# Will this change to a Trainium2 kernel pass its check?

The kernel runs 3 model parts in a row (tinyllama, hgrn, minicpm2) on the 8 cores of one Trainium2 chip. It is written with Tile and Bass and kept as a source tree under src/, which a build step joins into one file. The check builds it, runs it in the instruction-level simulator with the race detector on, and compares the outputs with a reference. The source before the change passes.

## The change

~~~diff
--- a/src/common/consts.py
+++ b/src/common/consts.py
@@ -9,7 +9,8 @@
     ("warm", 1024, FIRST, LAST),
     ("turn", 256, FIRST, "attn"),
     ("mask", 256, FIRST, "attn"),
-    ("landing", 8192, "up2", LAST, 2),
+    ("landingy0A", 8192, "up2", "qkv3"), ("landingy0B", 8192, "up2", "qkv3"),
+    ("landingy1A", 8192, "tail", LAST), ("landingy1B", 8192, "tail", LAST), ("landingy2", 6144, "tail", LAST),
     ("vec_rows", 256, FIRST, "qkv"),
     ("vec", 34 * 4, FIRST, LAST),
     ("tiny", 64, FIRST, LAST, 48),
@@ -42,8 +43,4 @@
     t = cx.tile("mask", [128, 128], BF16)
     nc.gpsimd.memset(t[:], 0.0)
     nc.gpsimd.affine_select(out=t[:], in_=t[:], compare_op=ALU.is_ge, fill=MASKED, base=0, pattern=[[-1, 128]], channel_multiplier=1)
-def landings(cx):
-    cx.live["landings"] = [cx.tile("landing", [128, 4096], BF16) for _ in range(2)]
-    for t in cx["landings"]:
-        cx.nc.gpsimd.memset(t[:], 0.0)
 
--- a/src/common/exchange.py
+++ b/src/common/exchange.py
@@ -3,69 +3,67 @@
 from src.common.ctx import F32
 GROUPS = [list(range(8))]
 ARMS = 256
-RING = 48
-LOOSE = 2
+SLOTS = 64
 ROWS = "R p f -> S p R f"
-TO_RANK0 = "rank0"
 class Exchange:
-    def __init__(self, cx, order):
-        self.cx, self.order, self.at, self.unread = cx, order, -1, {}
+    def __init__(self, cx, groups):
+        self.cx, self.groups, self.at, self.todo, self.unread = cx, groups, -1, [], {}
         self._open_next()
     def _open_next(self):
         self.at += 1
-        if self.at == len(self.order):
+        if self.at == len(self.groups):
             return
-        cx, (name, stream, tiles) = self.cx, self.order[self.at]
-        self._settle(stream)
-        if stream == TO_RANK0:
-            cx["landings"].reverse()
-            landing = [cx["landings"][0][:]]
-        else:
-            landing = [cx.tile(buffer, shape, dtype, chunk)[:] for buffer, chunk, shape, dtype in tiles]
-        slots = RING if self.at == 0 else 4 if len(tiles) > 1 else 2
-        self.opening = cx.tc.collective(replica_groups=GROUPS, shared_outs=landing, sems=slots, stream=stream, alternate_barrier_sems=stream == TO_RANK0)
+        cx, group = self.cx, self.groups[self.at]
+        self.todo = [name for name, _ in group]
+        self._settle()
+        landing = [cx.tile(buffer, shape, dtype, chunk)[:] for _, tiles in group for buffer, chunk, shape, dtype in tiles]
+        slots = SLOTS if self.at == 0 else 2 * len(landing)
+        self.opening = cx.tc.collective(replica_groups=GROUPS, shared_outs=landing, sems=slots, stream=f"group{self.at % 2}")
         self.cc = self.opening.__enter__()
         self.free = list(self.cc.sems)
-    def _close(self):
-        self.opening.__exit__(None, None, None)
-        self._open_next()
-    def _settle(self, stream):
-        old = list(self.unread)[:-LOOSE] if len(self.unread) > LOOSE else []
-        for key in [*old, *(k for k in self.unread if k[0] == stream)]:
-            if key in self.unread:
-                cc, slot, count, sources = self.unread.pop(key)
-                cc.wait_inc(slot, count, acquire_for_writing=sources, block_collective=True)
+        for name in self.todo:
+            if "landing" + name in cx.live:
+                cx.nc.vector.memset(cx["landing" + name][:], 0.0)
+    def _sent(self, name):
+        assert self.todo.pop(0) == name, name
+        if not self.todo:
+            self.opening.__exit__(None, None, None)
+            self._open_next()
+    def _settle(self, loose=2):
+        for key in list(self.unread)[: max(len(self.unread) - loose, 0)]:
+            cc, slot, count, sources = self.unread.pop(key)
+            cc.wait_inc(slot, count, acquire_for_writing=sources, block_collective=True)
     def finish(self):
-        for key in list(self.unread):
-            self._settle(key[0])
+        self._settle(0)
     def send(self, name, parts, form="repeat", last=True):
-        assert self.order[self.at][0] == name, (self.order[self.at], name)
+        assert self.todo[0] == name, (self.todo, name)
+        self._settle(6)
         cc, arrived, read = self.cc, self.free.pop(), self.free.pop()
         total = 0
         for dst, src, pattern in parts:
             total += cc.remote_dma_broadcast_einops(dst, src, remote_sem=arrived, local_sem=read, **{form: pattern})
         cc.wait_inc(arrived, total, acquire=[dst for dst, _, _ in parts])
         count = len(parts) * self.cx.nc.gpsimd.remote_dma_broadcast_local_sem_inc
-        self.unread[self.order[self.at][1], name, last] = (cc, read, count, [src for _, src, _ in parts])
+        self.unread[name, last] = (cc, read, count, [src for _, src, _ in parts])
         if last:
-            self._close()
+            self._sent(name)
     def send_192(self, name, full, half, sent_full, sent_half):
         self.send(name, [(full, sent_full, ROWS), (half[0:64, 1:9], sent_half, ROWS), (half[64:128, 0:8], sent_half, ROWS)])
     def send_words(self, name, dst, src):
         self.send(name, [(dst[:].bitcast(F32), src[:].bitcast(F32), ROWS)])
     def send_to_rank0(self, name, shape, src):
-        assert self.order[self.at][0] == name, (self.order[self.at], name)
-        cx, cc = self.cx, self.cc
+        assert self.todo[0] == name, (self.todo, name)
+        cx, cc, arrived = self.cx, self.cc, self.free.pop()
         rows, width = shape
-        dst = cx["landings"][0][:rows, : 8 * width].rearrange("p (r f) -> p r f", r=8)
+        dst = cx["landing" + name][:rows, : 8 * width].rearrange("p (r f) -> p r f", r=8)
         for arm in cx.tc.SwitchCoreId([mybir.EngineType.Pool], n=ARMS):
             rank = arm.logical % 8
             peer = _route(arm, rank, 0)
-            cc.remote_dma(dst[:, rank], src, remote_sem=cc.sems[0], pid=peer.peer_pid, routing_id=peer.peer_routing_id, dma_engine_mask=peer.peer_dma_mask)
+            cc.remote_dma(dst[:, rank], src, remote_sem=arrived, pid=peer.peer_pid, routing_id=peer.peer_routing_id, dma_engine_mask=peer.peer_dma_mask)
             if rank == 0:
                 engines = sum(bin(_route(arm, r, 0).peer_dma_mask).count("1") for r in range(8))
-                cc.wait_inc(cc.sems[0], engines, acquire=[dst])
-        self._close()
+                cc.wait_inc(arrived, engines, acquire=[dst])
+        self._sent(name)
         return dst
 def _route(arm, sender, receiver):
     return get_cc_xor_peer_info(arm.logical - arm.logical % 8 + sender, sender ^ receiver, node_id_4=arm.node_id_4)
--- a/src/hgrn/plan.py
+++ b/src/hgrn/plan.py
@@ -8,9 +8,9 @@
     ("keep", 768, "gatesA", "gatesB", 4), ("leave", 768, "gatesA", "gatesB", 2), ("feed", 768, "gatesA", "gatesB", 4),
     ("lift2", 768, "gatesA", "gatesB", 2), ("side2", 384, "gatesA", "gatesB", 4), ("trail", 768, "gatesA", "gatesB", 4),
     ("z", 384, "gatesA", "tail", 4), ("z_full", 3072, "upB", "proj2B"), ("z_half", 3456, "upB", "proj2B"),
-    ("xn2", 1536, "downB", "proj3", 2), ("xg2", 768, "downB", "qkv3", 2), ("xg2_all", 6144, "gatesA", "proj3", 2),
+    ("xn2", 1536, "downB", "proj3", 2), ("xg2", 768, "downB", "qkv3", 2), ("xg2_allA", 6144, "gatesA", "proj3"), ("xg2_allB", 6144, "up2", "proj3"),
     ("row4", 768, "mid", "proj3", 2), ("hid2", 1536, "mid", "proj3", 3),
-    ("part2", 6144, "up2", "up3", 2), ("recv2", 6144, "gatesB", "proj3", 2),
+    ("part2", 6144, "up2", "up3", 2), ("recv2A", 6144, "up2", "proj3"), ("recv2T", 768, "tail", "proj3"), ("recv2D", 5376, "tail", "proj3"),
     ("y1", 1536, "up2", "fin3"), ("x3", 100, "tail", "mix"), ("x3_all", 832, "tail", "qkv3"),
 ]
 def rows_192(name):
@@ -32,13 +32,11 @@
 def _half(c):
     every = [128, 8, 2 * c.n]
     return {
-        "z": ("z" + c.name, c.name, [("z_full", c.name, [128, 8, c.n], BF16), ("z_half", c.name, [128, 9, c.n], BF16)]),
-        "xg2": ("xg2" + c.name, c.name, [("xg2_all", c.name, every, BF16), ("sums_all", "xg2" + c.name, [8, c.n], F32)]),
-        "y1": ("y1" + c.name, "rank0", []),
+        "z": [("z_full", c.name, [128, 8, c.n], BF16), ("z_half", c.name, [128, 9, c.n], BF16)],
+        "xg2": [("xg2_all", c.name, every, BF16), ("sums_all", "xg2" + c.name, [8, c.n], F32)],
+        "y1": [("landing", "y1" + c.name, [128, 4096], BF16)],
     }
-def _part(c, stream):
-    return ("part2" + c.name, stream, [("recv2", c.name, [128, 8, 2 * c.n], BF16)])
-EXCHANGES = {name + c.name: item for c in (A, B) for name, item in _half(c).items()}
-EXCHANGES |= {"part2A": _part(A, "A"), "part2T": _part(TAIL, "T"), "part2D": _part(BODY, "B")}
-EXCHANGES["x3"] = ("x3", "T", [("x3_all", "", [128, 8, 50], BF16)])
+EXCHANGES = {name + c.name: tiles for c in (A, B) for name, tiles in _half(c).items()}
+EXCHANGES |= {"part2" + c.name: [("recv2", c.name, [128, 8, 2 * c.n], BF16)] for c in (A, TAIL, BODY)}
+EXCHANGES["x3"] = [("x3_all", "", [128, 8, 50], BF16)]
 
--- a/src/minicpm2/plan.py
+++ b/src/minicpm2/plan.py
@@ -9,8 +9,8 @@
     ("qz", 1880, "up2", "scores"), ("own3", 48, "up2", "mix"), ("spread3", 48, "mix", "mix"),
     ("p3", 1284, "scores", "mix"), ("pT3", 720, "mix", "mix"), ("p_new", 144, "up2", "mix"),
     ("m4", 768, "mix", "mix"), ("mA", 48, "mix", "fin3"), ("mB", 48, "mix", "fin3"),
-    ("m_full", 384, "tail", "proj3"), ("m_half", 432, "tail", "proj3"),
-    ("xn3", 192, "proj3", "proj3"), ("sq3", 96, "proj3", "proj3"), ("x4", 100, "proj3", "fin3"), ("x4_all", 832, "qkv3", "fin3"),
+    ("m_full", 384, "tail", "proj3"), ("m_half", 448, "tail", "proj3"),
+    ("xn3", 192, "proj3", "proj3"), ("sq3", 96, "proj3", "proj3"), ("x4", 100, "proj3", "fin3"), ("x4_all", 832, "tail", "fin3"),
     ("h4", KT * 24 * 2, "up3", "up3"), ("side3", 960, "up3", "up3"), ("hid3", 960, "up3", "up3"), ("hidT3", 192, "up3", "up3"),
     ("part3", 768, "up3", "fin3"), ("y2", 768, "fin3", "fin3"),
 ]
@@ -30,12 +30,12 @@
     Load("wq3", "up2", "qkv3", by_ktiles(KT, 320, 12, lambda ins: [(at, ins["minicpm2_w_" + x]) for at, x in ((0, "q"), (192, "k"), (256, "v"))])),
     Load("v_past", "gatesB", "mix", _past("minicpm2_v_past")),
     Load("wp3", "upA", "proj3", rows_192("minicpm2_w_o_own")),
-    Load("wgu3", "qkv3", "up3", by_ktiles(KT, 960, 3, lambda ins: [(0, ins["minicpm2_w_gate"]), (480, ins["minicpm2_w_up"])])),
+    Load("wgu3", "scores", "up3", by_ktiles(KT, 960, 3, lambda ins: [(0, ins["minicpm2_w_gate"]), (480, ins["minicpm2_w_up"])])),
     Load("wd3", "mix", "up3", [([120, 4, 1536], _down)]),
 ]
 EXCHANGES = {
-    "m": ("m", "T", [("m_full", "", [128, 8, SEQS], BF16), ("m_half", "", [128, 9, SEQS], BF16)]),
-    "x4": ("x4", "T", [("x4_all", "", [128, 8, 50], BF16)]),
-    "y2": ("y2", "rank0", []),
+    "m": [("m_full", "", [128, 8, SEQS], BF16), ("m_half", "", [128, 9, SEQS], BF16)],
+    "x4": [("x4_all", "", [128, 8, 50], BF16)],
+    "y2": [("landing", "y2", [128, 8 * 384], BF16)],
 }
 
--- a/src/schedule.py
+++ b/src/schedule.py
@@ -11,9 +11,9 @@
 LOADS = p1.LOADS + p2.LOADS + p3.LOADS
 BUFFERS = consts.BUFFERS + p1.BUFFERS + p2.BUFFERS + p3.BUFFERS + [b for load in LOADS for b in load.buffers()]
 EXCHANGES = p1.EXCHANGES | p2.EXCHANGES | p3.EXCHANGES
-ORDER = (
-    "mixA", "mixB", "xg1A", "xg1B", "part1A", "y0gA", "zA", "xg2A", "part1B", "y0gB", "zB", "part2A", "xg2B",
-    "y0A", "part2T", "y0B", "x3", "m", "part2D", "y1A", "x4", "y1B", "y2",
+GROUPS = (
+    ("mixA", "mixB", "xg1A", "xg1B"), ("part1A",), ("y0gA",), ("zA",), ("xg2A", "part1B"), ("y0gB",), ("zB",),
+    ("part2A", "xg2B", "y0A", "y0B"), ("part2T", "x3", "m", "part2D", "y1A", "x4", "y1B", "y2"),
 )
 ORDERED = {getattr(mybir.EngineType, e) for e in ("PE", "Activation", "DVE", "Pool", "SP")}
 ANY = tuple(range(7))
@@ -37,18 +37,18 @@
     inputs.load(cx)
     inputs.load_small(cx)
     vectors.load(cx)
-    cx.stream.feed("wo1", "wgu1")
-    cx.exchange = Exchange(cx, [EXCHANGES[name] for name in ORDER])
+    cx.stream.feed("wo1", "wgu1", "wd1")
+    cx.exchange = Exchange(cx, [[(name, EXCHANGES[name]) for name in group] for group in GROUPS])
 def tinyllama(cx):
     qkv1.run(cx)
     consts.build(cx)
+    attention.run(cx, {1: lambda: attention.send(cx, A), 2: lambda: attention.send(cx, B)})
     vectors.turn(cx)
     gates.prepare(cx)
-    attention.run(cx, {1: lambda: attention.send(cx, A), 2: lambda: attention.send(cx, B)})
     go(project1.run(cx, A, 0), project1.run(cx, B, 1))
     up, scale = mlp1.up_by_rows(cx, A), mlp1.row(cx, A)
     cx.stream.hold(some(up, 1))
-    cx.stream.feed("wd1", "wg2", "wp2", "k_past", "wd2", "wp3")
+    cx.stream.feed("wg2", "wp2", "k_past", "wd2", "wp3")
     some(up, 6)
     some(scale, 1)
     some(up, 3)
@@ -92,7 +92,6 @@
     cx.stream.hold(some(gated, 1))
     cx.stream.feed("v_past")
     go(gated, scan.run(cx, B))
-    consts.landings(cx)
     qkv3.prepare(cx)
     go(up, mlp2.down(cx, A, ANY))
     projected = project2.run(cx, B, 6)
@@ -103,7 +102,7 @@
     go(projected, turning)
     tail, scale = mlp2.up(cx, TAIL, B, ANY, early=True), mlp2.row(cx, B)
     some(tail, 1)
-    go(scale, finish1.store(cx, A, 6), tail, mlp2.down(cx, TAIL, ANY), finish1.store(cx, B, 5))
+    go(scale, finish1.store(cx, A, 6), finish1.store(cx, B, 5), tail, mlp2.down(cx, TAIL, ANY))
 def minicpm2(cx):
     body = (unit for stage in (mlp2.up(cx, BODY, B, (0, 1, 2)), mlp2.down(cx, BODY, (0, 1, 2))) for unit in stage)
     go(finish2.reduce(cx, A, A, 6))
@@ -111,10 +110,10 @@
     go(finish2.reduce(cx, TAIL, B, 6))
     some(body, 1)
     asking = qkv3.run(cx)
-    cx.stream.hold(some(asking, 1))
-    cx.stream.feed("wgu3")
+    some(asking, 1)
     some(body, 1)
     go(asking)
+    cx.stream.feed("wgu3")
     scored = scores.run(cx)
     some(scored, 1)
     some(body, 1)
--- a/src/tinyllama/attention.py
+++ b/src/tinyllama/attention.py
@@ -1,55 +1,54 @@
-from src.common import matmul, softmax, transpose
+from src.common import softmax, transpose
 from src.common.ctx import BF16, F32
 from src.common.exchange import ROWS
 from src.tinyllama import qkv
 from src.tinyllama.config import HEADS, TT
-LAG_NORM, LAG_FLIP, LAG_MIX = 1, 2, 4
+LAG_FLIP, LAG_MIX = 1, 2
 def run(cx, after):
-    items = [(t, head) for t in range(TT) for head in range(HEADS)]
-    cx.live["mix_banks"] = [None] * (HEADS // 2)
+    items = [(t, pair) for t in range(TT) for pair in range(HEADS // 2)]
+    cx.live["mix_banks"] = [cx.bank([128, 384], F32, (4 + pair,)) for pair in range(HEADS // 2)]
     p, pT = {}, {}
+    qkv.tile(cx, 0)
     for n in range(len(items) + LAG_MIX):
         if n < len(items):
-            t, head = items[n]
-            if n == 0:
-                qkv.tile(cx, 0)
-            p[n] = _weights(cx, t, head)
-            matmul.keep_warm(cx, 512 if t < 2 else 256, 7)
-            if head == 1 and t + 1 < TT:
+            t, pair = items[n]
+            p[n] = _weights(cx, t, pair)
+            if pair == 0 and t + 1 < TT:
                 qkv.tile(cx, t + 1)
-        if 0 <= n - LAG_NORM < len(items):
-            weights, total = p[n - LAG_NORM]
-            softmax.normalise(cx, weights, total)
         if 0 <= n - LAG_FLIP < len(items):
-            pT[n - LAG_FLIP] = _flip(cx, p.pop(n - LAG_FLIP)[0], *items[n - LAG_FLIP])
+            pT[n - LAG_FLIP] = [_flip(cx, weights, total, items[n - LAG_FLIP][0]) for weights, total in p.pop(n - LAG_FLIP)]
         if 0 <= n - LAG_MIX:
-            t, head = items[n - LAG_MIX]
-            _mix(cx, pT.pop(n - LAG_MIX), t, head)
-            if head == HEADS - 1 and t in after:
+            t, pair = items[n - LAG_MIX]
+            _mix(cx, pT.pop(n - LAG_MIX), t, pair)
+            if pair == HEADS // 2 - 1 and t in after:
                 after[t]()
-def _weights(cx, t, head):
-    nc, at, keys = cx.nc, (head % 2) * 64, (t + 1) * 128
-    ps = cx.bank([128, keys], F32, (0, 1, 6))
-    q, k = cx["qT"][at : at + 64, head // 2, t * 128 : keys], cx["kT"][at : at + 64, :keys]
-    nc.tensor.matmul(ps[:], lhsT=q, rhs=k, start=True, stop=False)
-    nc.tensor.matmul(ps[:, t * 128 :], lhsT=cx["ident"][:], rhs=cx["mask"][:], start=False, stop=True)
-    p = cx.tile("p", [128, keys], BF16)
-    return p[:], softmax.exponents(cx, ps[:], p[:])
-def _flip(cx, p, t, head):
+def _weights(cx, t, pair):
+    nc, keys, out = cx.nc, (t + 1) * 128, []
+    banks = [cx.bank([128, keys], F32, (0, 1, 6)) for _ in range(2)]
+    for side, ps in enumerate(banks):
+        at = side * 64
+        q, k = cx["qT"][at : at + 64, pair, t * 128 : keys], cx["kT"][at : at + 64, :keys]
+        nc.tensor.matmul(ps[:], lhsT=q, rhs=k, start=True, stop=False)
+    for ps in banks:
+        nc.tensor.matmul(ps[:, t * 128 :], lhsT=cx["ident"][:], rhs=cx["mask"][:], start=False, stop=True)
+    for ps in banks:
+        p = cx.tile("p", [128, keys], BF16)
+        out.append((p[:], softmax.exponents(cx, ps[:], p[:])))
+    return out
+def _flip(cx, p, total, t):
     nc = cx.nc
+    softmax.normalise(cx, p, total)
     ps = cx.bank([128, t + 1, 128], BF16, (2, 3))
     for j in range(t + 1):
         transpose.to_bank(cx, ps[:, j, :], [(0, p[:, j * 128 : j * 128 + 128])])
     pT = cx.tile("pT", [128, t + 1, 128], BF16)
     nc.scalar.copy(pT[:], ps[:])
     return pT
-def _mix(cx, pT, t, head):
-    if t == 0 and head % 2 == 0:
-        cx["mix_banks"][head // 2] = cx.bank([128, 384], F32, (4 + head // 2,))
-    at = (head % 2) * 64
-    out = cx["mix_banks"][head // 2][at : at + 64, t * 128 : t * 128 + 128]
-    for j in range(t + 1):
-        cx.nc.tensor.matmul(out, lhsT=cx["v"][:, j, :], rhs=pT[:, j, :], start=j == 0, stop=j == t)
+def _mix(cx, both, t, pair):
+    for side, pT in enumerate(both):
+        out = cx["mix_banks"][pair][side * 64 : side * 64 + 64, t * 128 : t * 128 + 128]
+        for j in range(t + 1):
+            cx.nc.tensor.matmul(out, lhsT=cx["v"][:, j, :], rhs=pT[:, j, :], start=j == 0, stop=j == t)
 def send(cx, chunk):
     nc = cx.nc
     mixT = cx.tile("mixT", [128, 2, chunk.n], BF16)
--- a/src/tinyllama/plan.py
+++ b/src/tinyllama/plan.py
@@ -10,9 +10,9 @@
     ("qT", 1536, "qkv", "attn"), ("kT", 768, "qkv", "attn"), ("v", 384, "qkv", "attn"),
     ("p", 768, "attn", "attn", 5), ("pT", 768, "attn", "attn", 6),
     ("mixT", 768, "attn", "upA", 2), ("mix_all", 6144, "in", "proj", 2),
-    ("xn1", 1536, "proj", "mid", 2), ("xg1", 768, "proj", "upB", 2), ("xg1_allA", 6144, "attn", "upA"), ("xg1_allB", 6144, "attn", "upB"),
+    ("xn1", 1536, "proj", "mid", 2), ("xg1", 768, "proj", "upB", 2), ("xg1_allA", 6144, "in", "upA"), ("xg1_allB", 6144, "in", "upB"),
     ("row2", 768, "upA", "upB", 2), ("hid1A", 2304, "upA", "upB"), ("hid1B", 2304, "upA", "downB"),
-    ("part1", 6144, "upA", "gatesB"), ("recv1", 6144, "proj", "mid"),
+    ("part1", 6144, "upA", "gatesB"), ("recv1A", 6144, "proj", "upB"), ("recv1B", 6144, "gatesA", "mid"),
     ("y0", 768, "upB", "tail", 2), ("y0g", 768, "upB", "up2", 2), ("y0g_all", 6144, "upA", "gatesB"),
 ]
 def _p_major(name, chunk):
@@ -33,7 +33,7 @@
     Load("wq", "in", "qkv", [([128, 4, 256], _p_major("tinyllama_w_q", 4)(k)) for k in range(0, KT, 4)]),
     Load("wo1", "in", "proj", by_ktiles(KT, 256, 8, lambda ins: [(0, ins["tinyllama_w_o"])])),
     Load("wgu1", "in", "upB", by_ktiles(KT, 2 * HIDDEN + 64, 2, lambda ins: [(0, ins["tinyllama_w_gate"]), (HIDDEN + 64, ins["tinyllama_w_up"])])),
-    Load("wd1", "upA", "downB", _down + [([128, 1, 2048], _down_last, _pad)]),
+    Load("wd1", "in", "downB", _down + [([128, 1, 2048], _down_last, _pad)]),
 ]
 def join_ends(cx, piece):
     t = cx.stream.arrived["wgu1"][piece]
@@ -41,11 +41,11 @@
 def _half(c):
     every = [128, 8, 2 * c.n]
     return {
-        "mix": ("mix" + c.name, c.name, [("mix_all", c.name, every, BF16)]),
-        "xg1": ("xg1" + c.name, c.name, [("xg1_all", c.name, every, BF16), ("sums_all", "xg1" + c.name, [8, c.n], F32)]),
-        "part1": ("part1" + c.name, c.name, [("recv1", c.name, every, BF16)]),
-        "y0g": ("y0g" + c.name, c.name, [("y0g_all", c.name, every, BF16), ("sums_all", "y0g" + c.name, [8, c.n], F32)]),
-        "y0": ("y0" + c.name, "rank0", []),
+        "mix": [("mix_all", c.name, every, BF16)],
+        "xg1": [("xg1_all", c.name, every, BF16), ("sums_all", "xg1" + c.name, [8, c.n], F32)],
+        "part1": [("recv1", c.name, every, BF16)],
+        "y0g": [("y0g_all", c.name, every, BF16), ("sums_all", "y0g" + c.name, [8, c.n], F32)],
+        "y0": [("landing", "y0" + c.name, [128, 4096], BF16)],
     }
-EXCHANGES = {name + c.name: item for c in (A, B) for name, item in _half(c).items()}
+EXCHANGES = {name + c.name: tiles for c in (A, B) for name, tiles in _half(c).items()}
 
--- a/src/tinyllama/qkv.py
+++ b/src/tinyllama/qkv.py
@@ -1,4 +1,4 @@
-from src.common import matmul, norm, transpose
+from src.common import norm, transpose
 from src.common.ctx import ALU, BF16, F32
 from src.tinyllama import inputs
 from src.tinyllama.config import D, KT, TT
@@ -13,12 +13,12 @@
     for k in range(KT):
         if k == 4:
             inputs.spread(cx)
+        if k == 11:
+            _tables(cx)
         for ps, w in zip(banks, weights):
             nc.tensor.matmul(ps[:], lhsT=w(k), rhs=cx["h1"][:, k, :], start=k == 0, stop=k == KT - 1)
-    matmul.keep_warm(cx, 4096, 0)
     kv, q0, q1 = banks
     raw_kv, raw_q = cx.tile("raw_kv", [128, 384], BF16), cx.tile("raw_q", [128, 2, 384], BF16)
-    _tables(cx)
     nc.scalar.mul(raw_kv[0:64], kv[0:64], 0.125)
     nc.vector.tensor_copy(raw_q[:, 0, :], q0[:])
     nc.scalar.copy(raw_q[:, 1, :], q1[:])
~~~

## Review

The diff replaces collectives by nine groups, moves landing tiles into single-use buffers and reorders attention. The first question is which files make up the source tree, so that the placement, exchange and scheduling code can be opened.

~~~text
$ wc -l src/*
    1 src/NAME
  206 src/build.py
   33 src/common/arena.py
    6 src/common/chunks.py
   48 src/common/consts.py
   28 src/common/ctx.py
   71 src/common/exchange.py
   19 src/common/glu.py
   13 src/common/matmul.py
   52 src/common/norm.py
   37 src/common/residual.py
   14 src/common/softmax.py
   59 src/common/stream.py
   16 src/common/timeline.py
    6 src/common/transpose.py
   31 src/common/vectors.py
    9 src/common/weave.py
   13 src/hgrn/config.py
   22 src/hgrn/finish.py
   41 src/hgrn/gates.py
   32 src/hgrn/mlp.py
   43 src/hgrn/plan.py
   17 src/hgrn/project.py
   16 src/hgrn/scan.py
    8 src/main.py
   14 src/minicpm2/cache.py
   16 src/minicpm2/config.py
   20 src/minicpm2/finish.py
   39 src/minicpm2/mix.py
   29 src/minicpm2/mlp.py
   40 src/minicpm2/plan.py
   22 src/minicpm2/project.py
   57 src/minicpm2/qkv.py
   13 src/minicpm2/scores.py
  131 src/schedule.py
   58 src/tinyllama/attention.py
   14 src/tinyllama/config.py
   15 src/tinyllama/finish.py
   48 src/tinyllama/inputs.py
   59 src/tinyllama/mlp.py
   50 src/tinyllama/plan.py
   26 src/tinyllama/project.py
   50 src/tinyllama/qkv.py
 1542 total
~~~

The diff alone does not show how buffers are placed in memory or when a buffer counts as live. What do the buffer list in src/common/consts.py and its build function look like before the change?

~~~text
$ cat -n src/common/consts.py | sed -n '1,60p'
1	from src.common.ctx import ALU, BF16, F32
2	from src.common.timeline import FIRST, LAST
3	MASKED = -(2.0**100)
4	BUFFERS = [
5	    ("ident", 256, FIRST, LAST),
6	    ("ident32", 512, FIRST, LAST),
7	    ("ones32", 512, FIRST, LAST),
8	    ("ones", 2, FIRST, LAST),
9	    ("warm", 1024, FIRST, LAST),
10	    ("turn", 256, FIRST, "attn"),
11	    ("mask", 256, FIRST, "attn"),
12	    ("landing", 8192, "up2", LAST, 2),
13	    ("vec_rows", 256, FIRST, "qkv"),
14	    ("vec", 34 * 4, FIRST, LAST),
15	    ("tiny", 64, FIRST, LAST, 48),
16	    ("sums", 768, "proj", "proj3", 3),
17	    ("sums_all", 768, "proj", "tail", 4),
18	    ("pre", 1536, "upA", "proj3", 3),
19	    ("side", 384, "upA", "proj3", 3),
20	    ("lift", 384, "upA", "proj3", 2),
21	    ("sq", 768, "proj", "tail", 2),
22	    ("y_own", 1024, "up2", LAST, 2),
23	]
24	def _diagonal(nc, t, value, base, columns):
25	    nc.gpsimd.affine_select(out=t, in_=t, compare_op=ALU.not_equal, fill=value, base=base, pattern=[[-1, columns]], channel_multiplier=1)
26	def identity(cx, name, dtype):
27	    t = cx.tile(name, [128, 128], dtype)
28	    cx.nc.gpsimd.memset(t[:], 0.0)
29	    _diagonal(cx.nc, t[:], 1.0, 0, 128)
30	def warm(cx):
31	    cx.nc.vector.memset(cx.tile("warm", [128, 512], BF16)[:], 0.0)
32	def build(cx):
33	    nc = cx.nc
34	    nc.vector.memset(cx.tile("ones32", [128, 128], F32)[:], 1.0)
35	    nc.vector.memset(cx.tile("ones", [128, 1], BF16)[:], 1.0)
36	    t = cx.tile("turn", [128, 128], BF16)
37	    nc.gpsimd.memset(t[:], 0.0)
38	    for block in range(4):
39	        up = block % 2 == 0
40	        _diagonal(nc, t[:, block * 32 : block * 32 + 32], -1.0 if up else 1.0, -32 * block + (-32 if up else 32), 32)
41	    nc.vector.memset(cx.tile("ones_row", [1, 192], BF16)[:], 1.0)
42	    t = cx.tile("mask", [128, 128], BF16)
43	    nc.gpsimd.memset(t[:], 0.0)
44	    nc.gpsimd.affine_select(out=t[:], in_=t[:], compare_op=ALU.is_ge, fill=MASKED, base=0, pattern=[[-1, 128]], channel_multiplier=1)
45	def landings(cx):
46	    cx.live["landings"] = [cx.tile("landing", [128, 4096], BF16) for _ in range(2)]
47	    for t in cx["landings"]:
48	        cx.nc.gpsimd.memset(t[:], 0.0)
~~~

The list shows sums_all starting at proj (consts.py line 17), but not how bytes are assigned. How does src/common/arena.py place buffers, and what happens if intervals do not fit or overlap?

~~~text
$ cat -n src/common/arena.py | sed -n '1,33p'
1	import random
2	from src.common.timeline import STAGE
3	LIMIT = 207 * 1024
4	ALIGN = 32
5	TRIES = 2000
6	def solve(buffers):
7	    rows = []
8	    for name, size, first, last, *slots in buffers:
9	        step, slots = -(-size // ALIGN) * ALIGN, slots[0] if slots else 1
10	        rows.append((step * slots, name, STAGE[first], STAGE[last], step, slots))
11	    assert len({r[1] for r in rows}) == len(rows), "two buffers share a name"
12	    tops = []
13	    for seed in range(TRIES):
14	        shuffle = random.Random(seed)
15	        weight = {r[1]: r[0] * (r[3] - r[2] + 2) * shuffle.uniform(0.4, 1.0) for r in rows}
16	        places, top = _place(sorted(rows, key=lambda r: (-weight[r[1]], r[1])))
17	        if top <= LIMIT:
18	            return places
19	        tops.append(top)
20	    raise AssertionError(f"no room: {min(tops)}; needed by stage {_needed(rows)}")
21	def _place(rows):
22	    placed, places = [], {}
23	    for total, name, first, last, step, slots in rows:
24	        at = 0
25	        for low, high in sorted((o, o + t) for o, t, f, l in placed if f <= last and first <= l):
26	            if at + total <= low:
27	                break
28	            at = max(at, high)
29	        placed.append((at, total, first, last))
30	        places[name] = (at, step, slots)
31	    return places, max(o + t for o, t, _, _ in placed)
32	def _needed(rows):
33	    return {stage: sum(r[0] for r in rows if r[2] <= n <= r[3]) for stage, n in STAGE.items()}
~~~

Arena answers: two buffers share bytes only if their inclusive stage intervals are disjoint, and an unsolved layout asserts. The arena lines left open how stage names map to numbers, which decides every lifetime in the changed lists. What is the order of stages in src/common/timeline.py?

~~~text
$ cat -n src/common/timeline.py | sed -n '1,16p'
1	NAMES = (
2	    "in", "qkv", "attn", "proj",
3	    "upA",
4	    "upB",
5	    "gatesA",
6	    "downB",
7	    "mid",
8	    "gatesB",
9	    "up2",
10	    "proj2B",
11	    "tail",
12	    "qkv3", "scores", "mix", "proj3",
13	    "up3", "fin3",
14	)
15	STAGE = {name: n for n, name in enumerate(NAMES)}
16	FIRST, LAST = NAMES[0], NAMES[-1]
~~~

The diff keeps the order of the sends except that y0B now comes before part2T, and the group order must match the program. What is the program order in src/schedule.py up to line 80?

~~~text
$ cat -n src/schedule.py | sed -n '1,80p'
1	from concourse import bass, mybir
2	from src.common import arena, consts, matmul, vectors
3	from src.common.chunks import A, B, BODY, TAIL
4	from src.common.ctx import BF16, F32, Ctx
5	from src.common.exchange import Exchange
6	from src.common.stream import Stream
7	from src.common.weave import run as go, some
8	from src.tinyllama import plan as p1, inputs, qkv as qkv1, attention, project as project1, mlp as mlp1, finish as finish1
9	from src.hgrn import plan as p2, gates, scan, project as project2, mlp as mlp2, finish as finish2
10	from src.minicpm2 import plan as p3, cache, qkv as qkv3, scores, mix, project as project3, mlp as mlp3, finish as finish3
11	LOADS = p1.LOADS + p2.LOADS + p3.LOADS
12	BUFFERS = consts.BUFFERS + p1.BUFFERS + p2.BUFFERS + p3.BUFFERS + [b for load in LOADS for b in load.buffers()]
13	EXCHANGES = p1.EXCHANGES | p2.EXCHANGES | p3.EXCHANGES
14	ORDER = (
15	    "mixA", "mixB", "xg1A", "xg1B", "part1A", "y0gA", "zA", "xg2A", "part1B", "y0gB", "zB", "part2A", "xg2B",
16	    "y0A", "part2T", "y0B", "x3", "m", "part2D", "y1A", "x4", "y1B", "y2",
17	)
18	ORDERED = {getattr(mybir.EngineType, e) for e in ("PE", "Activation", "DVE", "Pool", "SP")}
19	ANY = tuple(range(7))
20	def run(tc, ins, outs):
21	    places = arena.solve(BUFFERS)
22	    with tc.tile_pool(name="arena", bufs=1) as sbuf, tc.psum_pool(name="banks", bufs=1) as psum:
23	        cx = Ctx(tc, dict(ins), outs, sbuf, psum, places)
24	        owned = bass.ds((cx.pid % 6) * 256, 256)
25	        for name in ("hgrn_w_o", "minicpm2_w_o"):
26	            cx.ins[name + "_own"] = cx.ins[name][:, owned]
27	        cx.stream = Stream(cx, LOADS)
28	        with tc.manual_schedule(engines=ORDERED):
29	            start(cx)
30	            hgrn(cx, tinyllama(cx))
31	            minicpm2(cx)
32	            cx.exchange.finish()
33	def start(cx):
34	    consts.warm(cx)
35	    consts.identity(cx, "ident", BF16)
36	    consts.identity(cx, "ident32", F32)
37	    inputs.load(cx)
38	    inputs.load_small(cx)
39	    vectors.load(cx)
40	    cx.stream.feed("wo1", "wgu1")
41	    cx.exchange = Exchange(cx, [EXCHANGES[name] for name in ORDER])
42	def tinyllama(cx):
43	    qkv1.run(cx)
44	    consts.build(cx)
45	    vectors.turn(cx)
46	    gates.prepare(cx)
47	    attention.run(cx, {1: lambda: attention.send(cx, A), 2: lambda: attention.send(cx, B)})
48	    go(project1.run(cx, A, 0), project1.run(cx, B, 1))
49	    up, scale = mlp1.up_by_rows(cx, A), mlp1.row(cx, A)
50	    cx.stream.hold(some(up, 1))
51	    cx.stream.feed("wd1", "wg2", "wp2", "k_past", "wd2", "wp3")
52	    some(up, 6)
53	    some(scale, 1)
54	    some(up, 3)
55	    go(scale)
56	    some(up, 4)
57	    scale, down = mlp1.row(cx, B), mlp1.down(cx, A, ANY)
58	    some(scale, 1)
59	    go(up)
60	    up = mlp1.up(cx, B, early=True)
61	    some(up, 1)
62	    go(scale)
63	    some(up, 1)
64	    go(down)
65	    return up
66	def hgrn(cx, up):
67	    summed = finish1.reduce(cx, A, 6)
68	    some(up, 2)
69	    some(summed, 1)
70	    some(up, 1)
71	    go(summed)
72	    go(up)
73	    cx.stream.feed("wgu2", count=3)
74	    p2.join_ends(cx)
75	    go(gates.run(cx, A, (0, 1, 2, 3, 4)), scan.run(cx, A))
76	    down, projected = mlp1.down(cx, B, ANY), project2.run(cx, A, 6)
77	    some(down, 6)
78	    cx.stream.hold(some(projected, 1))
79	    cx.stream.feed("wgu2")
80	    some(down, 1)
~~~

Five engines run in program order (schedule.py lines 18 and 28), and the order up to line 80 matches the send names so far. The diff opens group 0 in start with sums_all declared from proj. vectors.turn now follows attention while vec_rows ends at qkv. Which tiles does vectors.turn read and write?

~~~text
$ cat -n src/common/vectors.py | sed -n '1,31p'
1	from concourse import bass
2	from src.common.ctx import BF16, F32
3	ROWS = {
4	    "tinyllama_g_m": 0, "hgrn_g_a": 2, "hgrn_g_m": 4, "hgrn_b_u": 6, "hgrn_b_f": 8, "minicpm2_g_a": 10, "minicpm2_g_m": 22,
5	}
6	COUNT = 34
7	OWNED = ("hgrn_g_a", "hgrn_g_m")
8	def load(cx):
9	    nc = cx.nc
10	    t = cx.tile("vec_rows", [COUNT, 128], BF16)
11	    nc.vector.memset(t[:], 0.0)
12	    for name, row in ROWS.items():
13	        v = cx.ins[name]
14	        v = v[bass.ds((cx.pid % 6) * 256, 256)] if name in OWNED else v[:]
15	        queue = nc.sync if name in OWNED else nc.scalar
16	        full = v.shape[0] // 128
17	        queue.dma_start(out=t[row : row + full, :], in_=v[: full * 128].rearrange("(r c) -> r c", c=128))
18	        if v.shape[0] % 128:
19	            queue.dma_start(out=t[row + full : row + full + 1, : v.shape[0] % 128], in_=v[full * 128 :].rearrange("(r c) -> r c", r=1))
20	    b = cx.tile("bias_o", [1, 256], BF16)
21	    nc.sync.dma_start(out=b[:], in_=cx.ins["hgrn_b_o"][bass.ds((cx.pid % 6) * 256, 256)].unsqueeze(0))
22	def turn(cx):
23	    nc, t = cx.nc, cx["vec_rows"]
24	    ps = cx.bank([128, COUNT], BF16, (7,))
25	    nc.tensor.transpose(ps[:], t[:], cx["ident"][:COUNT, :COUNT])
26	    nc.vector.tensor_copy(cx.tile("vec", [128, COUNT], F32)[:], ps[:])
27	def columns(cx, name, count):
28	    return cx["vec"][:, ROWS[name] : ROWS[name] + count]
29	def column(cx, name, n=0):
30	    at = ROWS[name] + n
31	    return cx["vec"][:, at : at + 1]
~~~

vectors.turn reads vec_rows on the tensor engine into bank 7 (lines 23 to 26), so in the changed order this read follows all of attention. Which tinyllama buffers begin at qkv, attn or proj, and could therefore lie under vec_rows or sums_all?

~~~text
$ cat -n src/tinyllama/plan.py | sed -n '1,50p'
1	from src.common.chunks import A, B
2	from src.common.ctx import BF16, F32
3	from src.common.stream import Load, by_ktiles
4	from src.tinyllama.config import HIDDEN, KT
5	BUFFERS = [
6	    ("x", 4096, "in", "qkv", 3), ("x_own", 1536, "in", "proj"), ("junk", 4096, "in", "qkv"), ("h1", 12288, "in", "qkv"),
7	    ("sums1", 12, "in", "qkv"), ("gain1", 32, "in", "qkv"), ("wkv", 4096, "in", "qkv"),
8	    ("angles", 768, "in", "qkv", 2), ("turned", 1536, "qkv", "attn", 2), ("row1", 1536, "qkv", "qkv"),
9	    ("raw_kv", 768, "qkv", "attn"), ("raw_q", 1536, "qkv", "attn"), ("rot", 1024, "attn", "attn", 6),
10	    ("qT", 1536, "qkv", "attn"), ("kT", 768, "qkv", "attn"), ("v", 384, "qkv", "attn"),
11	    ("p", 768, "attn", "attn", 5), ("pT", 768, "attn", "attn", 6),
12	    ("mixT", 768, "attn", "upA", 2), ("mix_all", 6144, "in", "proj", 2),
13	    ("xn1", 1536, "proj", "mid", 2), ("xg1", 768, "proj", "upB", 2), ("xg1_allA", 6144, "attn", "upA"), ("xg1_allB", 6144, "attn", "upB"),
14	    ("row2", 768, "upA", "upB", 2), ("hid1A", 2304, "upA", "upB"), ("hid1B", 2304, "upA", "downB"),
15	    ("part1", 6144, "upA", "gatesB"), ("recv1", 6144, "proj", "mid"),
16	    ("y0", 768, "upB", "tail", 2), ("y0g", 768, "upB", "up2", 2), ("y0g_all", 6144, "upA", "gatesB"),
17	]
18	def _p_major(name, chunk):
19	    def piece(k):
20	        def fill(ins, t):
21	            return [(t[:], ins[name].rearrange("(p kt) n -> p kt n", kt=KT)[:, k : k + chunk])]
22	        return fill
23	    return piece
24	def _kv_piece(ins, t):
25	    return [(t[:, i], ins["tinyllama_w_" + x].rearrange("(p kt) n -> p kt n", kt=KT)) for i, x in enumerate("kv")]
26	def _down_last(ins, t):
27	    return [(t[0:64, 0], ins["tinyllama_w_down"][640:704])]
28	def _pad(nc, t):
29	    nc.vector.memset(t[64:128, 0], 0.0)
30	_down = by_ktiles(5, 2048, 2, lambda ins: [(0, ins["tinyllama_w_down"][0:640])])
31	LOADS = [
32	    Load("wkv_raw", "in", "qkv", [([128, 2, KT, 64], _kv_piece)]),
33	    Load("wq", "in", "qkv", [([128, 4, 256], _p_major("tinyllama_w_q", 4)(k)) for k in range(0, KT, 4)]),
34	    Load("wo1", "in", "proj", by_ktiles(KT, 256, 8, lambda ins: [(0, ins["tinyllama_w_o"])])),
35	    Load("wgu1", "in", "upB", by_ktiles(KT, 2 * HIDDEN + 64, 2, lambda ins: [(0, ins["tinyllama_w_gate"]), (HIDDEN + 64, ins["tinyllama_w_up"])])),
36	    Load("wd1", "upA", "downB", _down + [([128, 1, 2048], _down_last, _pad)]),
37	]
38	def join_ends(cx, piece):
39	    t = cx.stream.arrived["wgu1"][piece]
40	    cx.nc.scalar.copy(t[:, :, HIDDEN : HIDDEN + 64], t[:, :, 2 * HIDDEN :])
41	def _half(c):
42	    every = [128, 8, 2 * c.n]
43	    return {
44	        "mix": ("mix" + c.name, c.name, [("mix_all", c.name, every, BF16)]),
45	        "xg1": ("xg1" + c.name, c.name, [("xg1_all", c.name, every, BF16), ("sums_all", "xg1" + c.name, [8, c.n], F32)]),
46	        "part1": ("part1" + c.name, c.name, [("recv1", c.name, every, BF16)]),
47	        "y0g": ("y0g" + c.name, c.name, [("y0g_all", c.name, every, BF16), ("sums_all", "y0g" + c.name, [8, c.n], F32)]),
48	        "y0": ("y0" + c.name, "rank0", []),
49	    }
50	EXCHANGES = {name + c.name: item for c in (A, B) for name, item in _half(c).items()}
~~~

rot, p, pT and mixT begin at attn (plan.py lines 9 to 13) and are free to lie under vec_rows, which ends at qkv. What the pool does when a tile is placed at an offset whose older tile still has later reads is open. Which pages in docs/ describe offset tiles and release waits?

~~~text
$ grep -rnE 'offset=|shared_outs|releas|acquire_for_writing|block_collective' docs
(library or docs, not printed)
~~~

The search pointed to docs/trainium-docs/programming-models/02-tile.md, lines 48 to 65, on tile offsets. What does a first write wait for when an older tile on the same bytes still has reads later in the program?

~~~text
$ cat -n docs/trainium-docs/programming-models/02-tile.md | sed -n '44,68p'
(library or docs, not printed)
~~~

The page answers: for tiles placed with an offset, the first write of one waits for the last use of those written before it on its bytes. Hazards so far: sums_all bytes before proj, and vec_rows under attn tiles. New hazard: _settle(6) may leave early source waits until finish. Which sends exist, with which sources and how many per name?

~~~text
$ grep -rnE 'exchange\.|xg2\"|\"sums\"|def send' src
src/minicpm2/mix.py:39:    cx.exchange.send_192("m", cx["m_full"], cx["m_half"], mA[:], mB[:])
src/minicpm2/project.py:21:    cx.exchange.send_words("x4", cx["x4_all"], x4)
src/minicpm2/finish.py:5:    recv = cx.exchange.send_to_rank0("y2", (128, 384), cx["part3"][:])
src/schedule.py:32:            cx.exchange.finish()
src/common/consts.py:16:    ("sums", 768, "proj", "proj3", 3),
src/common/exchange.py:41:    def send(self, name, parts, form="repeat", last=True):
src/common/exchange.py:52:    def send_192(self, name, full, half, sent_full, sent_half):
src/common/exchange.py:54:    def send_words(self, name, dst, src):
src/common/exchange.py:56:    def send_to_rank0(self, name, shape, src):
src/common/residual.py:16:    cx.exchange.send(name + chunk.name, [(every[:], sent[:].rearrange("p m t -> p (m t)"), ROWS)], last=False)
src/common/residual.py:17:def send_sums(cx, chunk, name):
src/common/residual.py:22:    sums = cx.tile("sums", [1, n], F32)
src/common/residual.py:24:    cx.exchange.send(name + chunk.name, [(cx["sums_all" + name + chunk.name][:], sums[:], "R p f -> S (R p) f")])
src/common/residual.py:34:    every = cx.exchange.send_to_rank0(name + chunk.name, (rows, groups * 256), own[:].rearrange("p g c -> p (g c)"))
src/tinyllama/mlp.py:59:    cx.exchange.send("part1" + chunk.name, [(recv[:], part[:].rearrange("p s m t -> p s (m t)"), "R p S f -> S p R f")], form="rearrange")
src/tinyllama/project.py:21:def send(cx, chunk, ps, gain, name, kept):
src/tinyllama/attention.py:53:def send(cx, chunk):
src/tinyllama/attention.py:58:    cx.exchange.send("mix" + chunk.name, [(cx["mix_all" + chunk.name][:], mixT[:].rearrange("p m t -> p (m t)"), ROWS)])
src/hgrn/mlp.py:6:    return norm.gathered_row(cx, cx["sums_allxg2" + whole.name][:OWNERS], whole.groups, D, "row4", (7,), whole.name)
src/hgrn/mlp.py:32:    cx.exchange.send("part2" + part.name, [(recv[:], out[:].rearrange("p s m t -> p s (m t)"), "R p S f -> S p R f")], form="rearrange")
src/hgrn/project.py:12:    send(cx, chunk, ps, "hgrn_g_m", "xg2", "xn2")
src/hgrn/project.py:14:    residual.send_sums(cx, chunk, "xg2")
src/hgrn/plan.py:11:    ("xn2", 1536, "downB", "proj3", 2), ("xg2", 768, "downB", "qkv3", 2), ("xg2_all", 6144, "gatesA", "proj3", 2),
src/hgrn/plan.py:36:        "xg2": ("xg2" + c.name, c.name, [("xg2_all", c.name, every, BF16), ("sums_all", "xg2" + c.name, [8, c.n], F32)]),
src/hgrn/finish.py:19:    cx.exchange.send_words("x3", cx["x3_all"], x3)
src/hgrn/scan.py:15:    cx.exchange.send_192("z" + chunk.name, cx["z_full" + chunk.name], cx["z_half" + chunk.name], sent[0][:], sent[1][:])
~~~

The sends answer: after y0B, unread holds at most two xg2B entries, and part2T, x3, m and part2D add one each, so _settle(6) before x4 sees at most six entries and pops nothing. The diff shows wgu3 and p3 starting at scores, wd3, m4 and pT3 at mix, while xg2 ends at qkv3. A late source wait matters if it counts as a use of the source tile. Which tile.py lines define that?

~~~text
$ grep -rnE 'acquire_for_writing|def wait_inc' lib/concourse/tile.py
(library or docs, not printed)
~~~

The search pointed to tile.py lines 727 to 801 for wait_inc. Does the text say that acquire_for_writing makes the wait the last access of the source buffer, and that a later writer of those bytes follows it?

~~~text
$ cat -n lib/concourse/tile.py | sed -n '727,804p'
(library or docs, not printed)
~~~

The text answers in part: this core's later writes of a buffer in acquire_for_writing wait; whether the wait counts as the last use of the source tile is not said there. The placement itself stays unprinted and open.

## Verdict

1. The change merges 23 collectives into nine groups, opens the receive tiles of a whole group at once, and moves vectors.turn behind attention. For tiles placed with an offset, Tile orders a first write behind the last use of the tiles written before it on those bytes; arena.py line 25 separates only overlapping stage intervals.
2. sums_all still starts at proj (consts.py line 17), but group 0 takes two of its slots in start. Buffers ending at or before attn, such as h1, rot and qT, may share these bytes and would wait for the later readers of those slots. Before, xg1A opened after mixB.
3. vec_rows ends at qkv, yet vectors.turn line 25 reads it after attention; rot, p and pT may lie there.
4. _settle(stream) is gone. In group 8, _settle(6) sees at most six entries and pops none, so xg2B's source wait comes in finish. xg2 ends at qkv3, while wgu3, p3 and wd3 begin later; on its bytes they would wait for finish, which follows their consumers.
5. The offsets were not seen. Three independent overlaps can close a cycle, so deadlock weighs most.

Forecast: deadlock.

## The check

~~~text
tile_stack_tinyllama_hgrn_minicpm2.py: 41 modules, 1369 lines
E   concourse.bass_interp.DeadlockException: Deadlock detected!
E   Tile wg2.00_887 (needed by I-5043, InstRemoteWaitInc from src/common/stream.py:35) is waiting for a slot of tag 'offset=22528 bytes=5120 bufs=1 align_bytes=32' of pool 'arena' (bufs=1); live tiles on the bytes of that tag's free slots: mix_all1_249.
E   Tile row10_412 (needed by I-413, InstTensorCopy from src/common/norm.py:29) is waiting for a slot of tag 'offset=142656 bytes=1536 bufs=1 align_bytes=32' of pool 'arena' (bufs=1); live tiles on the bytes of that tag's free slots: sums_all0_251, sums_all1_253.
E   If tiles on the same bytes must be live at the same time, give one of them other bytes, for example with offset= or a larger ring window.
Core 0 deadlocked waiting for tile slot wg2.00_887 (space=SB, bytes=655360, tag=Some("offset=22528 bytes=5120 bufs=1 align_bytes=32_arena_95")) in I-5043
Core 0 deadlocked waiting for tile slot row10_412 (space=SB, bytes=196608, tag=Some("offset=142656 bytes=1536 bufs=1 align_bytes=32_arena_95")) in I-413
(cores stuck: [0]; every core's waits and its program are in check.log)
1 failed
~~~

## Finding the cause

The check answers: the build stops because row10_412 waits for bytes held by sums_all0_251 and sums_all1_253, and wg2.00_887 waits behind mix_all1_249. Which tile does src/common/norm.py line 29 write?

~~~text
$ cat -n src/common/norm.py | sed -n '1,52p'
1	from concourse import mybir
2	from src.common.ctx import ALU, F32, I32
3	EPS = 1e-6
4	def scale_columns(cx, sums, dim):
5	    nc, shape = cx.nc, list(sums.shape)
6	    mean = cx.tile("tiny", shape, F32)
7	    nc.vector.tensor_scalar(out=mean[:], in0=sums, scalar1=1.0 / dim, scalar2=EPS, op0=ALU.mult, op1=ALU.add)
8	    return rsqrt(cx, mean)
9	def rsqrt(cx, x):
10	    nc, shape = cx.nc, list(x.shape)
11	    guess, y0 = cx.tile("tiny", shape, I32), cx.tile("tiny", shape, I32)
12	    nc.vector.tensor_scalar(out=guess[:], in0=x[:].bitcast(I32), scalar1=1, scalar2=None, op0=ALU.logical_shift_right)
13	    nc.vector.tensor_scalar(out=y0[:], in0=guess[:], scalar1=-1.0, scalar2=float(0x5F1FFFF9), op0=ALU.mult, op1=ALU.add)
14	    y = y0[:].bitcast(F32)
15	    for slope, top in ((0.703952253, 0.703952253 * 2.38924456), (0.5, 1.5)):
16	        square, rest, better = (cx.tile("tiny", shape, F32) for _ in range(3))
17	        nc.vector.tensor_tensor(out=square[:], in0=y, in1=y, op=ALU.mult)
18	        nc.vector.scalar_tensor_tensor(out=rest[:], in0=square[:], scalar=-slope, in1=x[:], op0=ALU.mult, op1=ALU.mult)
19	        nc.vector.scalar_tensor_tensor(out=better[:], in0=rest[:], scalar=top, in1=y, op0=ALU.add, op1=ALU.mult)
20	        y = better[:]
21	    return better
22	def row_broadcast(cx, scale, name, ring, chunk=""):
23	    nc, (rows, n) = cx.nc, scale.shape
24	    ps = cx.bank([128, n * rows], F32, ring)
25	    for i in range(n):
26	        lhsT = scale[:, i : i + 1].to_broadcast([rows, 128])
27	        nc.tensor.matmul(ps[:, i * rows : (i + 1) * rows], lhsT=lhsT, rhs=cx["ident32"][:rows, :rows], start=i == 0, stop=i == n - 1)
28	    out = cx.tile(name, [128, n * rows], F32, chunk)
29	    nc.scalar.copy(out[:], ps[:])
30	    return out
31	def gathered_row(cx, sums, groups, dim, name, ring, chunk):
32	    nc, (senders, tokens) = cx.nc, sums.shape
33	    rows = tokens // groups
34	    ps = cx.bank([rows, groups], F32, ring)
35	    for g in range(groups):
36	        nc.tensor.matmul(ps[:, g : g + 1], lhsT=sums[:, g * rows : (g + 1) * rows], rhs=cx["ones32"][:senders, 0:1], start=g == 0, stop=g == groups - 1)
37	    scale = scale_columns(cx, ps[:], dim)
38	    yield
39	    row_broadcast(cx, scale, name, ring, chunk)
40	    yield
41	def square_sums(cx, squares, groups, out, ring):
42	    nc, m, tokens = cx.nc, squares.shape[1], squares.shape[2]
43	    rows = tokens // groups
44	    ps = cx.bank([rows, groups], F32, ring)
45	    for g in range(groups):
46	        for i in range(m):
47	            nc.tensor.matmul(ps[:, g : g + 1], lhsT=squares[:, i, g * rows : (g + 1) * rows], rhs=cx["ones"][:], start=i == 0, stop=i == m - 1)
48	    nc.vector.tensor_copy(out, ps[:])
49	def total(cx, parts):
50	    out = cx.tile("tiny", [parts.shape[0], parts.shape[2]], F32)
51	    cx.nc.vector.tensor_reduce(out=out[:], in_=parts.rearrange("p r n -> p n r"), axis=mybir.AxisListType.X, op=ALU.add)
52	    return out
~~~

row1 is declared from qkv to qkv with 1536 bytes, the size in the message, while sums_all is opened in start. Where in the changed source are sums_all, vec_rows and row1 declared or read?

~~~text
$ grep -rnE 'sums_all|vec_rows|"row1"|vectors\.turn|Exchange\(cx' src
src/schedule.py:41:    cx.exchange = Exchange(cx, [[(name, EXCHANGES[name]) for name in group] for group in GROUPS])
src/schedule.py:46:    vectors.turn(cx)
src/common/consts.py:14:    ("vec_rows", 256, FIRST, "qkv"),
src/common/consts.py:18:    ("sums_all", 768, "proj", "tail", 4),
src/common/vectors.py:10:    t = cx.tile("vec_rows", [COUNT, 128], BF16)
src/common/vectors.py:23:    nc, t = cx.nc, cx["vec_rows"]
src/common/residual.py:24:    cx.exchange.send(name + chunk.name, [(cx["sums_all" + name + chunk.name][:], sums[:], "R p f -> S (R p) f")])
src/tinyllama/mlp.py:9:    return norm.gathered_row(cx, cx["sums_allxg1" + chunk.name][:], chunk.groups, D, "row2", (7,), chunk.name)
src/tinyllama/plan.py:8:    ("angles", 768, "in", "qkv", 2), ("turned", 1536, "qkv", "attn", 2), ("row1", 1536, "qkv", "qkv"),
src/tinyllama/plan.py:45:        "xg1": [("xg1_all", c.name, every, BF16), ("sums_all", "xg1" + c.name, [8, c.n], F32)],
src/tinyllama/plan.py:47:        "y0g": [("y0g_all", c.name, every, BF16), ("sums_all", "y0g" + c.name, [8, c.n], F32)],
src/tinyllama/qkv.py:29:    row = norm.row_broadcast(cx, scale, "row1", (7,))
src/hgrn/gates.py:12:    scale = norm.gathered_row(cx, cx["sums_ally0g" + chunk.name][:OWNERS], chunk.groups, D, "row3", (7,), chunk.name)
src/hgrn/mlp.py:6:    return norm.gathered_row(cx, cx["sums_allxg2" + whole.name][:OWNERS], whole.groups, D, "row4", (7,), whole.name)
src/hgrn/plan.py:36:        "xg2": [("xg2_all", c.name, every, BF16), ("sums_all", "xg2" + c.name, [8, c.n], F32)],
~~~

The lines answer: norm.py lines 28 and 29 create and write row1, called from qkv.py line 29, and tinyllama/mlp.py line 9 reads sums_allxg1 later. sums_all still starts at proj in consts.py line 18. Does an interval from FIRST remove both reported waits?

The message names row10_412, written at src/common/norm.py line 29, waiting for bytes of sums_all0_251 and sums_all1_253. The change's GROUPS puts mixA, mixB, xg1A and xg1B into one group, and schedule.py line 41 opens it in start, so Exchange creates two sums_all tiles before qkv. consts.py line 18 still declares sums_all from proj, so arena placed it on row1's bytes, which live at qkv. Those two tiles are released only after sums_allxg1 is read (tinyllama/mlp.py line 9), which needs attention, which needs row1: a cycle. wg2.00_887, waiting for mix_all1_249, is likely held by the same stop, since mix_all is read in projection behind attention. An interval from FIRST covers the opening in start, as that of xg1_allA and xg1_allB already does with in.

~~~diff
--- a/src/common/consts.py
+++ b/src/common/consts.py
@@ -15,7 +15,7 @@
     ("vec", 34 * 4, FIRST, LAST),
     ("tiny", 64, FIRST, LAST, 48),
     ("sums", 768, "proj", "proj3", 3),
-    ("sums_all", 768, "proj", "tail", 4),
+    ("sums_all", 768, FIRST, "tail", 4),
     ("pre", 1536, "upA", "proj3", 3),
     ("side", 384, "upA", "proj3", 3),
     ("lift", 384, "upA", "proj3", 2),
~~~

The wait of row10_412 on sums_all should go, and the build likely passes with wg2 free as well. Two risks remain likely candidates for another stop: vec_rows, read after attention though it ends at qkv, and source waits left until finish, both depending on the new placement.

~~~text
tile_stack_tinyllama_hgrn_minicpm2.py: 41 modules, 1369 lines
E   concourse.bass_interp.DeadlockException: Deadlock detected!
E   Tile wg2.00_887 (needed by I-5043, InstRemoteWaitInc from src/common/stream.py:35) is waiting for a slot of tag 'offset=22528 bytes=5120 bufs=1 align_bytes=32' of pool 'arena' (bufs=1); live tiles on the bytes of that tag's free slots: mix_all1_249.
E   Tile pT5_631 (needed by I-632, InstTensorCopy from src/tinyllama/attention.py:45) is waiting for a slot of tag 'offset=55872 bytes=512 bufs=1 align_bytes=32' of pool 'arena' (bufs=1); live tiles on the bytes of that tag's free slots: vec_rows0_156.
E   Tile bank3_662 (needed by I-663, InstMatmult from src/common/transpose.py:6) is waiting for a slot of tag 'offset=6144 bytes=2048 bufs=1 align_bytes=32' of pool 'banks' (bufs=1); all of that tag's slots are held by bank3_628.
E   If the tiles on a line above must be live at the same time, raise bufs= for their tag or give some of them another tag.
E   If tiles on the same bytes must be live at the same time, give one of them other bytes, for example with offset= or a larger ring window.
Core 0 deadlocked waiting for tile slot wg2.00_887 (space=SB, bytes=655360, tag=Some("offset=22528 bytes=5120 bufs=1 align_bytes=32_arena_95")) in I-5043
Core 0 deadlocked waiting for tile slot pT5_631 (space=SB, bytes=65536, tag=Some("offset=55872 bytes=512 bufs=1 align_bytes=32_arena_95")) in I-632
Core 0 deadlocked waiting for tile slot bank3_662 (space=PSUM, bytes=262144, tag=Some("offset=6144 bytes=2048 bufs=1 align_bytes=32_banks_98")) in I-663
(cores stuck: [0]; every core's waits and its program are in check.log)
1 failed
~~~

The first cause is gone: no line names sums_all any more. Now pT5_631 waits for vec_rows0_156, and bank3_662 waits for bank3_628. consts.py line 14 still ends vec_rows at qkv. Does an interval up to attn free pT, bank 3 and wg2?

With sums_all cured, the message names pT5_631, created for the copy at src/tinyllama/attention.py line 45, waiting for bytes of vec_rows0_156. The change moved vectors.turn behind attention.run (schedule.py line 46), so the transpose of vec_rows at vectors.py line 25 comes after all of attention on the in-order tensor engine. consts.py line 14 still ends vec_rows at qkv, so arena placed pT, which lives at attn, on its bytes. pT waits for that transpose, and the transpose stands behind the matmuls that read pT: a cycle. bank3_662 waits for bank3_628, likely the bank that the stuck copy has to read, and wg2 for mix_all1_249, likely read behind the same stop. An interval through attn keeps vec_rows off the bytes of pT.

~~~diff
--- a/src/common/consts.py
+++ b/src/common/consts.py
@@ -11,7 +11,7 @@
     ("mask", 256, FIRST, "attn"),
     ("landingy0A", 8192, "up2", "qkv3"), ("landingy0B", 8192, "up2", "qkv3"),
     ("landingy1A", 8192, "tail", LAST), ("landingy1B", 8192, "tail", LAST), ("landingy2", 6144, "tail", LAST),
-    ("vec_rows", 256, FIRST, "qkv"),
+    ("vec_rows", 256, FIRST, "attn"),
     ("vec", 34 * 4, FIRST, LAST),
     ("tiny", 64, FIRST, LAST, 48),
     ("sums", 768, "proj", "proj3", 3),
~~~

The wait of pT on vec_rows should go, and with it likely those of bank 3 and wg2. The check likely passes unless the source waits left until finish, such as that of xg2B, hold bytes that a buffer from scores on needs in the new placement.

~~~text
tile_stack_tinyllama_hgrn_minicpm2.py: 41 modules, 1369 lines
E   concourse.bass_interp.DeadlockException: Deadlock detected!
E   Tile wgu3.00_3528 (needed by I-5143, InstRemoteWaitInc from src/common/stream.py:35) is waiting for a slot of tag 'offset=173376 bytes=5760 bufs=1 align_bytes=32' of pool 'arena' (bufs=1); live tiles on the bytes of that tag's free slots: xg21_2427.
E   If tiles on the same bytes must be live at the same time, give one of them other bytes, for example with offset= or a larger ring window.
Core 0 deadlocked waiting for tile slot wgu3.00_3528 (space=SB, bytes=737280, tag=Some("offset=173376 bytes=5760 bufs=1 align_bytes=32_arena_95")) in I-5143
(cores stuck: [0]; every core's waits and its program are in check.log)
1 failed
~~~

The second cause is gone: no line names vec_rows. Now wgu3.00_3528 waits for xg21_2427, the second xg2 slot. Where do the settle calls and the sends of part2T, x3, m, part2D and x4 stand in the changed source, by line?

~~~text
$ grep -rnE '_settle|self\.unread|exchange\.(send|finish)|feed\("wgu3"|"xg2"' src
src/minicpm2/mix.py:39:    cx.exchange.send_192("m", cx["m_full"], cx["m_half"], mA[:], mB[:])
src/minicpm2/project.py:21:    cx.exchange.send_words("x4", cx["x4_all"], x4)
src/minicpm2/finish.py:5:    recv = cx.exchange.send_to_rank0("y2", (128, 384), cx["part3"][:])
src/schedule.py:32:            cx.exchange.finish()
src/schedule.py:116:    cx.stream.feed("wgu3")
src/common/exchange.py:10:        self.cx, self.groups, self.at, self.todo, self.unread = cx, groups, -1, [], {}
src/common/exchange.py:18:        self._settle()
src/common/exchange.py:32:    def _settle(self, loose=2):
src/common/exchange.py:33:        for key in list(self.unread)[: max(len(self.unread) - loose, 0)]:
src/common/exchange.py:34:            cc, slot, count, sources = self.unread.pop(key)
src/common/exchange.py:37:        self._settle(0)
src/common/exchange.py:40:        self._settle(6)
src/common/exchange.py:47:        self.unread[name, last] = (cc, read, count, [src for _, src, _ in parts])
src/common/residual.py:16:    cx.exchange.send(name + chunk.name, [(every[:], sent[:].rearrange("p m t -> p (m t)"), ROWS)], last=False)
src/common/residual.py:24:    cx.exchange.send(name + chunk.name, [(cx["sums_all" + name + chunk.name][:], sums[:], "R p f -> S (R p) f")])
src/common/residual.py:34:    every = cx.exchange.send_to_rank0(name + chunk.name, (rows, groups * 256), own[:].rearrange("p g c -> p (g c)"))
src/tinyllama/mlp.py:59:    cx.exchange.send("part1" + chunk.name, [(recv[:], part[:].rearrange("p s m t -> p s (m t)"), "R p S f -> S p R f")], form="rearrange")
src/tinyllama/attention.py:57:    cx.exchange.send("mix" + chunk.name, [(cx["mix_all" + chunk.name][:], mixT[:].rearrange("p m t -> p (m t)"), ROWS)])
src/hgrn/mlp.py:32:    cx.exchange.send("part2" + part.name, [(recv[:], out[:].rearrange("p s m t -> p s (m t)"), "R p S f -> S p R f")], form="rearrange")
src/hgrn/project.py:12:    send(cx, chunk, ps, "hgrn_g_m", "xg2", "xn2")
src/hgrn/project.py:14:    residual.send_sums(cx, chunk, "xg2")
src/hgrn/plan.py:11:    ("xn2", 1536, "downB", "proj3", 2), ("xg2", 768, "downB", "qkv3", 2), ("xg2_allA", 6144, "gatesA", "proj3"), ("xg2_allB", 6144, "up2", "proj3"),
src/hgrn/plan.py:36:        "xg2": [("xg2_all", c.name, every, BF16), ("sums_all", "xg2" + c.name, [8, c.n], F32)],
src/hgrn/finish.py:19:    cx.exchange.send_words("x3", cx["x3_all"], x3)
src/hgrn/scan.py:15:    cx.exchange.send_192("z" + chunk.name, cx["z_full" + chunk.name], cx["z_half" + chunk.name], sent[0][:], sent[1][:])
~~~

The settle lines show when a source wait is popped, by count alone. part2's last send also pends, and y2 starts at fin3. In src/hgrn/mlp.py, which tile is part2's source and where does its send stand?

~~~text
$ cat -n src/hgrn/mlp.py | sed -n '1,32p'
1	from src.common import glu, matmul, norm
2	from src.common.chunks import within
3	from src.common.ctx import BF16, F32
4	from src.hgrn.config import D, KT, OWNERS
5	def row(cx, whole):
6	    return norm.gathered_row(cx, cx["sums_allxg2" + whole.name][:OWNERS], whole.groups, D, "row4", (7,), whole.name)
7	def up(cx, part, whole, ring, early=False):
8	    x = cx["xg2_all" + whole.name]
9	    tokens = within(part, whole)
10	    hid = cx.tile("hid2", [128, 4, part.n], BF16, part.name)
11	    ktiles = [(k, x[:, k // 2, (k % 2) * whole.n + tokens.start : (k % 2) * whole.n + tokens.stop]) for k in range(KT)]
12	    for i in range(4):
13	        ps = cx.bank([128, 2, part.n], F32, ring)
14	        for side, at in enumerate((i * 128, 512 + i * 128)):
15	            last = matmul.accumulate(cx, [(ps[:, side], lambda k, at=at: cx.stream.ktile("wgu2", k)[:, at : at + 128])], ktiles)
16	        if early and i == 0:
17	            yield last
18	        glu.gated_pair(cx, ps[:], cx["row4" + whole.name][:, tokens], hid[:, i, :])
19	        yield
20	def down(cx, part, ring):
21	    nc, hid, n = cx.nc, cx["hid2" + part.name], part.n
22	    out = cx.tile("part2", [128, 8, 2, n], BF16)
23	    nc.gpsimd.memset(out[:, OWNERS:], 0.0)
24	    for s in range(OWNERS):
25	        ps = cx.bank([128, 2, n], F32, ring)
26	        for m in range(2):
27	            at = s * 256 + m * 128
28	            matmul.accumulate(cx, [(ps[:, m], lambda k, at=at: cx.stream.ktile("wd2", k)[:, at : at + 128])], [(k, hid[:, k, :]) for k in range(4)])
29	        (nc.scalar.copy if s % 2 else nc.vector.tensor_copy)(out[:, s], ps[:])
30	        yield
31	    recv = cx["recv2" + part.name]
32	    cx.exchange.send("part2" + part.name, [(recv[:], out[:].rearrange("p s m t -> p s (m t)"), "R p S f -> S p R f")], form="rearrange")
~~~

exchange.py line 40 calls _settle(6) ahead of a send and line 37 settles the rest at finish; hgrn/mlp.py line 22 makes part2 the part2 source. Does settling every earlier source ahead of each send release xg21_2427 before wgu3 needs its bytes?

The message names wgu3.00_3528, fed at schedule.py line 116, waiting for bytes of xg21_2427, the source of xg2B's first send (residual.py line 16). Its read wait stays in unread. The change dropped the settling per stream and settles by count alone: the opening behind y0B leaves the last two entries, both of xg2B, and exchange.py line 40 calls _settle(6). Before x4 there are six entries, xg2B twice, part2T, x3, m and part2D, so nothing is popped, and the wait comes only in finish. xg2 ends at qkv3 in hgrn/plan.py line 11, and wgu3 begins at scores on its bytes. The load waits for finish, which follows the readers of wgu3. Settling all earlier sources ahead of each send keeps the groups.

~~~diff
--- a/src/common/exchange.py
+++ b/src/common/exchange.py
@@ -37,7 +37,7 @@
         self._settle(0)
     def send(self, name, parts, form="repeat", last=True):
         assert self.todo[0] == name, (self.todo, name)
-        self._settle(6)
+        self._settle(0)
         cc, arrived, read = self.cc, self.free.pop(), self.free.pop()
         total = 0
         for dst, src, pattern in parts:
~~~

The wait of wgu3 on xg21_2427 should go, since xg2B's wait now stands ahead of part2T at the latest. The build likely passes and the run likely agrees with the reference. The landing memset behind the ready signal is the one likely remaining risk, of a data race.

~~~text
tile_stack_tinyllama_hgrn_minicpm2.py: 41 modules, 1369 lines
Relative error of output 0 in the simulator: 4.647e-03
Relative error of output 1 in the simulator: 6.338e-03
Relative error of output 2 in the simulator: 6.594e-03
1 passed
~~~

The fix was run again with one part left out at a time (lines of the changed kernel):
- src/common/consts.py:14: needed; without it: E   concourse.bass_interp.DeadlockException: Deadlock detected!
- src/common/consts.py:18: needed; without it: E   concourse.bass_interp.DeadlockException: Deadlock detected!
- src/common/exchange.py:40: needed; without it: E   concourse.bass_interp.DeadlockException: Deadlock detected!

## Why

Tile's scheduler stopped the build on three tile cycles in turn. Group 0, opened in start, created two sums_all tiles before qkv, while consts.py declared that buffer from proj; row1 needed the same bytes. vectors.turn moved behind attention, yet vec_rows ended at qkv, and pT waited for it. _settle(6) in exchange.py popped nothing before x4, so the wait for xg2B's source came only in finish(), and wgu3 waited for xg21_2427. With all three patches the check passed; leaving out any one brought back a deadlock, printed without tile names. Whether a looser count than _settle(0) passes, and whether wg2's wait merely followed, was not isolated. In these runs the build failed where a tile was held outside its declared stages while another on its bytes was needed before its release, and passed where no such wait remained.

Read before the verdict: src/common/consts.py:1-60, src/common/arena.py:1-33, src/common/timeline.py:1-16, src/schedule.py:1-80, src/common/vectors.py:1-31, src/tinyllama/plan.py:1-50, docs/trainium-docs/programming-models/02-tile.md:44-68, lib/concourse/tile.py:727-804.
